# Will this change to a Trainium2 kernel pass its check?

The kernel runs 3 model parts in a row (sdxl, openelm, qwen317) on the 8 cores of one Trainium2 chip. It is written with Tile and Bass and kept as a source tree under src/, which a build step joins into one file. The check builds it, runs it in the instruction-level simulator with the race detector on, and compares the outputs with a reference. The source before the change passes.

## The change

~~~diff
--- a/src/common/fold.py
+++ b/src/common/fold.py
@@ -11,16 +11,15 @@
     for b in range(2):
         inst = s.pe.eng.matmul(pair[:, b, 0:320], s.k.t["lanes2"][:, :], row[:, 320 * b:320 * b + 320], start=alone, stop=alone)
     return s.pe.did(inst)
-def project(s, pair, lhs, w, steps, first=True, last=True):
+def project(s, pair, lhs, w, steps, first=True, last=True, banks=range(2)):
     pe, counts = s.pe, []
-    for b in range(2):
+    for b in banks:
         for i in steps:
             for c in range(2):
                 col = 640 * c + 320 * b
                 inst = pe.eng.matmul(pair[64 * c:64 * c + 64, b, 0:320], lhs(i), w(i)[:, col:col + 320],
                                      start=first and i == steps[0], stop=last and i == steps[-1])
-        if last:
-            counts.append(pe.did(inst))
+        counts.append(pe.did(inst))
     return counts
 PIECES = ((0, 3), (3, 5))
 def layer_norm(s, pair, n, gain, bias, xg, xn, st, small, stage, eps, ahead=None, beside=None):
--- a/src/schedule.py
+++ b/src/schedule.py
@@ -32,36 +32,37 @@
             send_next()
             with section(k, "sums") as s:
                 consts.make_sums(s)
-        stream.go("gate0", sent=["opS0", "opS1a", "opS1b", "ckvS"])
+        stream.go("gate0", "gate1", sent=["opS0", "opS1a", "opS1b", "ckvS"])
         cross_kv.halves(k)
         rows.first(k)
         cross.exchange_rows(k)
         cross.run(k)
-        stream.go("gate1", "up0", sent=["h2Sa", "h2Sb"])
+        stream.go("up0", "up1", sent=["h2Sa", "h2Sb"])
         cross.exchange_sums(k)
+        stream.go("down0", sent=["coS0", "coS1"])
         rows.last(k)
         ffn.gather(k)
         setup.burst(k, "small_tables", k.pool, tables.small_loads(k))
-        stream.go("up1", "down0", "down1", "e_qkv", "e_wo0", "e_wo1", "e_wo2", sent=["h3Sab"])
+        stream.go("down1", "e_qkv", "e_wo0", "e_wo1", "e_wo2", "e_gate", sent=["h3Sab"])
         ffn.run(k)
         ffn.exchange(k)
         hand_over.finish(k)
-        stream.go("e_gate", "e_up", *q("gate", 0, 2), sent=["rsS0", "rsS1", "rsS2", "rsS3a", "rsS3b"])
+        stream.go("e_up", *q("gate", 0, 4), sent=["rsS0", "rsS1", "rsS2", "rsS3a", "rsS3b"])
         with e_qkv.exchange(k):
             hand_over.run(k)
-        stream.go("e_down", *q("gate", 2, 4), sent=["e_kvS"])
+        stream.go("e_down", *q("gate", 4, 6), sent=["e_kvS"])
         hand_over.send_out(k)
         e_attn.run(k)
         e_ffn.gather(k)
-        stream.go(*q("gate", 4, 8), *q("up", 0, 5), sent=["e_hS"])
+        stream.go(*q("gate", 6, 8), *q("up", 0, 5), sent=["e_hS"])
         hand_over.store_out(k)
         with e_ffn.exchange(k):
             e_ffn.run(k)
-        stream.go(*q("up", 5, 8), *q("down", 0, 1), sent=["e_rsS0", "e_rsS1a", "e_rsS1b"])
+        stream.go(*q("up", 5, 8), sent=["e_rsS0", "e_rsS1a", "e_rsS1b"])
         q_intake.run(k)
         q_ffn.gather(k)
         q_intake.send_out(k)
-        stream.go(*q("down", 1, 4), sent=["q_hS"])
+        stream.go(*q("down", 0, 4), sent=["q_hS"])
         q_intake.store_out(k)
         q_ffn.run(k)
         q_ffn.exchange(k)
--- a/src/sdxl/cross.py
+++ b/src/sdxl/cross.py
@@ -15,100 +15,116 @@
         inst = pe.eng.transpose(view[:, i, :], t["ckH"][:, 128 * i:128 * i + 128], t["ident"][:, :])
     n = pe.did(inst)
     warm(s, 6, "rows")
-    return lambda: act.take(pe, n, t["ckT"][:], view)
+    return lambda: s.ready(act, act.take(pe, n, t["ckT"][:], view), s.k.pair[3])
 class Groups:
     def __init__(self, s):
         self.s, st = s, s.k.t["stc"]
         self.nmax, self.tot, self.inv = st[:, 0:10], st[:, 10:20], st[:, 20:30]
-        self.scored, self.exps = {}, {}
+        self.ps, self.at, self.found, self.exps, self.mixed = {}, {}, {}, {}, {}
     def blocks(self, g):
         side, first, n = GROUPS[g]
         return slice(BLOCKS * side + first, BLOCKS * side + first + n)
-    def rows(self, side, kk):
-        c, j = kk // 5, kk % 5
-        return self.s.k.t[("h2S", "h2R")[side] + "ab"[j // 3]][:, c, j % 3, :]
+    def cells(self, name, g):
+        return [self.s.k.t[name][:, b, :] for b in range(self.blocks(g).start, self.blocks(g).stop)]
     def queries(self, g, lane):
         s, t, (side, first, n) = self.s, self.s.k.t, GROUPS[g]
         ps = t.bank("cross", "queries", g).rearrange("p (b n) -> p b n", b=8)
+        rows = lambda kk: t[("h2S", "h2R")[side] + "ab"[kk % 5 // 3]][:, kk // 5, kk % 5 % 3, :]
         for b in range(n):
             for kk in TILES:
                 col = 128 * (first + b)
-                inst = s.pe.eng.matmul(ps[:, b, :], t["s_wcq"][:, kk, col:col + 128], self.rows(side, kk), start=kk == TILES[0], stop=kk == TILES[-1])
+                inst = s.pe.eng.matmul(ps[:, b, :], t["s_wcq"][:, kk, col:col + 128], rows(kk), start=kk == TILES[0], stop=kk == TILES[-1])
         return lane, lane.take(s.pe, s.pe.did(inst), t["cqT"][:, self.blocks(g), :], ps[:, 0:n, :], SCALE)
     def scores(self, g, ready):
         s, t, (_, first, n) = self.s, self.s.k.t, GROUPS[g]
         s.pe.wait(*ready)
-        ps, at = t.bank("cross", "scores", g).rearrange("p (b n) -> p b n", b=4), self.blocks(g).start
-        for b in range(n):
+        ps = self.ps[g] = t.bank("cross", "scores", g).rearrange("p (b n) -> p b n", b=4)[:, 0:n, :]
+        for b, query in enumerate(self.cells("cqT", g)):
             for p in range(2):
                 rows = slice(64 * p, 64 * p + 64)
-                inst = s.pe.eng.matmul(ps[rows, b, :], t["cqT"][rows, at + b, :], t["ckT"][rows, first + b, :], start=True, stop=True)
-        self.scored[g] = ps, s.pe.did(inst)
-    def softmax(self, g):
-        t, (_, _, n), cols = self.s.k.t, GROUPS[g], self.blocks(g)
-        ps, m = self.scored[g]
-        m = minus_max(self.s, m, ps[:, 0:n, :], self.nmax[:, cols])
-        self.exps[g] = exponentials(self.s, m, [ps[:, b, :] for b in range(n)], [t["cP"][:, b, :] for b in range(cols.start, cols.stop)],
-                                    self.nmax[:, cols], self.tot[:, cols])
+                inst = s.pe.eng.matmul(ps[rows, b, :], query[rows], t["ckT"][rows, first + b, :], start=True, stop=True)
+        self.at[g] = s.pe.did(inst)
+    def maxima(self, g):
+        self.found[g] = minus_max(self.s, self.at[g], self.ps[g], self.nmax[:, self.blocks(g)])
+    def exponentials(self, g):
+        cols, n = self.blocks(g), GROUPS[g][2]
+        self.exps[g] = exponentials(self.s, self.found[g], [self.ps[g][:, b, :] for b in range(n)], self.cells("cP", g), self.nmax[:, cols], self.tot[:, cols])
     def normalize(self, g):
-        t, cols = self.s.k.t, self.blocks(g)
-        return self.s.dve, divide(self.s, self.exps[g], [t["cP"][:, b, :] for b in range(cols.start, cols.stop)], self.tot[:, cols], self.inv[:, cols])
-    def turn(self, g, ready, lane):
-        s, t, n, cols = self.s, self.s.k.t, GROUPS[g][2], self.blocks(g)
+        cols = self.blocks(g)
+        return self.s.dve, divide(self.s, self.exps[g], self.cells("cP", g), self.tot[:, cols], self.inv[:, cols])
+    def turn(self, g, ready):
+        s, n = self.s, GROUPS[g][2]
         s.pe.wait(*ready)
-        pt = t.bank("cross", "turned", g).bitcast(BF16).rearrange("p (b n) -> p b n", b=8)
-        for b in range(n):
-            inst = s.pe.eng.transpose(pt[:, b, :], t["cP"][:, cols.start + b, :], t["ident"][:, :])
-        return lane, lane.take(s.pe, s.pe.did(inst), t["cPT"][:, cols, :], pt[:, 0:n, :])
+        self.ps[g] = s.k.t.bank("cross", "turned", g).bitcast(BF16).rearrange("p (b n) -> p b n", b=8)[:, 0:n, :]
+        for b, cell in enumerate(self.cells("cP", g)):
+            inst = s.pe.eng.transpose(self.ps[g][:, b, :], cell, s.k.t["ident"][:, :])
+        self.at[g] = s.pe.did(inst)
+    def put(self, g, lane):
+        return lane, lane.take(self.s.pe, self.at[g], self.s.k.t["cPT"][:, self.blocks(g), :], self.ps[g])
     def mix(self, g, ready, lane):
-        s, t, (_, first, n), cols = self.s, self.s.k.t, GROUPS[g], self.blocks(g)
+        s, t, (_, first, n), bank = self.s, self.s.k.t, GROUPS[g], g % 2
         s.pe.wait(*ready)
+        if bank in self.mixed:
+            s.pe.wait(*self.mixed[bank])
         mp = t.bank("cross", "mixed", g).rearrange("p (b n) -> p b n", b=8)
-        for b in range(n):
+        for b, cell in enumerate(self.cells("cPT", g)):
             for p in range(2):
                 col = 128 * (first + b) + 64 * p
-                inst = s.pe.eng.matmul(mp[64 * p:64 * p + 64, b, :], t["cvH"][:, col:col + 64], t["cPT"][:, cols.start + b, 64 * p:64 * p + 64], start=True, stop=True)
-        return lane, lane.take(s.pe, s.pe.did(inst), t["cmT"][:, cols, :], mp[:, 0:n, :])
+                inst = s.pe.eng.matmul(mp[64 * p:64 * p + 64, b, :], t["cvH"][:, col:col + 64], cell[:, 64 * p:64 * p + 64], start=True, stop=True)
+        self.mixed[bank] = lane, lane.take(s.pe, s.pe.did(inst), t["cmT"][:, self.blocks(g), :], mp[:, 0:n, :])
+        return self.mixed[bank]
 def attend(s):
     t, pe, act, dve, g = s.k.t, s.pe, s.act, s.dve, Groups(s)
-    own, theirs = t.pair_of("cross", "next"), t.pair_of("cross", "theirs")
     q = [g.queries(0, act), g.queries(1, dve)]
     s.ready(pe, pe.n, t["h2Sa"], t["h2Sb"])
     g.scores(0, q[0])
-    g.softmax(0)
-    g.scores(1, q[1])
-    g.softmax(1)
-    q += g.queries(2, dve), g.queries(3, dve)
+    g.maxima(0)
+    g.exponentials(0)
+    for i in (2, 3):
+        pe.wait(*q[i - 2])
+        q.append(g.queries(i, dve))
     s.ready(pe, pe.n, t["s_wcq"])
+    for i in (2, 3, 1):
+        g.scores(i, q[i])
+    warm(s, 2, "cross")
     for i in (2, 3):
-        g.scores(i, q[i])
-        g.softmax(i)
-    pe.wait(act, g.exps[0])
-    warm(s, 2, "cross")
-    normed = {i: g.normalize(i) for i in (0, 2, 3)}
-    put = {2: g.turn(2, normed[2], act), 3: g.turn(3, normed[3], dve)}
-    normed[1] = g.normalize(1)
-    mixed = g.mix(2, put[2], act), g.mix(3, put[3], dve)
-    put |= {0: g.turn(0, normed[0], act), 1: g.turn(1, normed[1], dve)}
-    mix, w = (lambda i: t["cmT"][:, i, :]), (lambda i: t["s_wco"][:, i % BLOCKS, :])
-    for each in mixed:
+        g.maxima(i)
+        g.exponentials(i)
+    g.turn(0, g.normalize(0))
+    warm(s, 1, "cross")
+    g.maxima(1)
+    g.exponentials(1)
+    for i in (2, 3):
+        g.turn(i, g.normalize(i))
+    put = {2: g.put(2, dve), 3: g.put(3, act)}
+    theirs = g.mix(2, put[2], dve), g.mix(3, put[3], act)
+    put[0] = g.put(0, act)
+    normed = g.normalize(1)
+    pair, mix, w = t.pair_of("cross", "theirs"), (lambda i: t["cmT"][:, i, :]), (lambda i: t["s_wco"][:, i % BLOCKS, :])
+    for each in theirs:
         pe.wait(*each)
-    counts = project(s, theirs, mix, w, range(BLOCKS, 2 * BLOCKS))
-    for b, lane in enumerate((act, dve)):
-        out = t[f"coS{b}"]
-        s.ready(lane, lane.take(pe, counts[b], out[:], theirs[:, b, 0:320]), out)
-    for i in range(2):
-        pe.wait(*mixed[i])
-    for each in [g.mix(0, put[0], act), g.mix(1, put[1], dve)]:
+    def send(b, lane):
+        n = project(s, pair, mix, w, range(BLOCKS, 2 * BLOCKS), banks=(b,))[0]
+        s.ready(lane, lane.take(pe, n, t[f"coS{b}"][:], pair[:, b, 0:320]), t[f"coS{b}"])
+    send(0, act)
+    g.turn(1, normed)
+    put[1] = g.put(1, dve)
+    own = [g.mix(0, put[0], act)]
+    send(1, dve)
+    own.append(g.mix(1, put[1], act))
+    for each in own:
         pe.wait(*each)
-    project(s, own, mix, w, range(BLOCKS), first=False, last=False)
+    project(s, t.pair_of("cross", "next"), mix, w, range(BLOCKS), first=False, last=False)
 def run(k):
+    t, others = k.t, (k.pair[0], k.pair[1], k.pair[3])
     with section(k, "cross") as s:
+        s.early(s.act, t["cqT"][:, 0, 0:1], t["cP"][:, 0, 0:1], t["stc"][:, 10:11])
+        s.early(s.dve, t["cqT"][:, 3, 0:1], t["stc"][:, 0:1])
         attend(s)
         s.finished(s.pe, "h2Ra", "h2Rb", "ckT", "cqT", "cP", "cPT", "cmT", "cvH", "s_wco", "ident", *k.pair)
         s.seal(s.act, s.dve)
-        s.finished(s.act, "stc", "cP", "cPT", "cmT", "cqT", "epsc", *k.pair)
-        s.finished(s.dve, "stc", "cP", "cPT", "cmT", "cqT", *k.pair)
+        s.finished(s.act, "stc", "cP", "cPT", "cmT", "cqT", "epsc", *others)
+        s.finished(s.dve, "stc", "cP", "cPT", "cmT", "cqT", *others)
 def exchange_rows(k):
     to_sibling(k, [(k.t["h2R" + x], k.t["h2S" + x]) for x in "ab"])
 def exchange_sums(k):
--- a/src/sdxl/ffn.py
+++ b/src/sdxl/ffn.py
@@ -24,7 +24,7 @@
                        first=steps[0] == order[0], last=steps[-1] == order[-1])
         if n:
             out[i] = q, ps, n
-    ahead = 0
+    ahead = 8 - HIDDEN
     for steps in ROWS_SENT[:-1]:
         for i in range(HIDDEN):
             product(gates, t["s_wg"], i, steps)
--- a/src/sdxl/plan.py
+++ b/src/sdxl/plan.py
@@ -6,8 +6,8 @@
              ("out0", (5, 7, 6), ("product", "spare")), ("out1", (0, 1, 3, 2), ("scores", "turned")), ("idle", (4,), ("mixed",))],
     "rows": [("sums", (0, 1), ()), ("spread", (2, 3, 4, 5), ()), ("vectors", (7,), ()), ("small", (2,), ("spread",)),
              ("turned", (3, 2), ("spread", "small")), ("keys_turned", (7,), ("vectors",)), ("next", (4, 5), ("spread",)), ("spare", (6,), ())],
-    "cross": [("next", (4, 5), ()), ("queries", (6, 7, 6, 7), ()), ("scores", (0, 1, 2, 3), ()), ("spare", (0,), ("scores",)),
-              ("turned", (0, 1, 2, 3), ("scores", "spare")), ("mixed", (6, 7, 6, 7), ("queries",)), ("theirs", (2, 3), ("turned",))],
+    "cross": [("next", (4, 5), ()), ("queries", (6, 7, 6, 7), ()), ("scores", (0, 1, 2, 3), ()), ("spare", (7,), ("queries",)),
+              ("turned", (0, 1, 2, 3), ("scores",)), ("mixed", (6, 7, 6, 7), ("queries", "spare")), ("theirs", (2, 3), ("turned",))],
     "ffn": [("spare", (7,), ()), ("ring", tuple(range(8)), ("spare",))],
     "sum": [("sums", (6, 7), ()), ("spare", (4,), ())],
 }
@@ -24,12 +24,12 @@
     ("s_wg", 0, [128, 10, 640], BF16, "s_mix", "s_ffn"),
     ("s_wu", 12800, [128, 10, 640], BF16, "s_mix", "s_ffn"),
     ("s_wdn", 111360, [128, 5, 1280], BF16, "s_mix", "s_ffn"),
-    ("stl", 132352, [128, 20], F32, "s_rows", "s_rows"),
+    ("stl", 105088, [128, 20], F32, "s_rows", "s_rows"),
     ("resid", 133376, [128, 640], F32, "s_oproj", "end"),
     ("rows6", 166912, [2, 6, 640], BF16, "setup", "s_rows"),
     ("row_down", 135936, [2, 640], BF16, "setup", "e_in"),
     ("norm4", 161792, [128, 4, 640], BF16, "s_rows", "s_rows"),
-    ("xg", 199680, [128, 640], F32, "s_rows", "s_rows"),
+    ("xg", 105472, [128, 640], F32, "s_rows", "s_rows"),
     *((f"opR{m}", 37120 + 2560 * m, [128, 1280], BF16, "s_self", "s_oproj") for m in range(2)),
     ("ckR", 141312, [128, 8, 160], BF16, "s_self", "s_rows"),
     ("cvR", 143872, [128, 8, 160], BF16, "s_self", "s_rows"),
@@ -55,18 +55,18 @@
     ("mem", 111360, [128, 2048], BF16, "setup", "s_self"),
     ("memT", 115456, [128, 16, 128], BF16, "s_self", "s_self"),
     ("ckvS", 146432, [128, 320], BF16, "s_self", "s_mix"),
-    ("ckT", 179712, [128, 5, 128], BF16, "s_rows", "s_rows"),
-    ("c_xn", 182272, [128, 640], BF16, "s_rows", "s_rows"),
+    ("ckT", 92160 + 1280, [128, 5, 128], BF16, "s_rows", "s_rows"),
+    ("c_xn", 94720, [128, 640], BF16, "s_rows", "s_rows"),
     *((f"{n}H", 90880 + 1280 * i, [128, 640], BF16, "s_oproj", "s_rows") for i, n in enumerate(("ck", "cv"))),
     *((f"h2{x}a", 85760 + 1280 * i, [128, 2, 3, 64], BF16, "s_rows", "s_rows") for i, x in enumerate("SR")),
     *((f"h2{x}b", 86528 + 1280 * i, [128, 2, 2, 64], BF16, "s_rows", "s_rows") for i, x in enumerate("SR")),
     *((f"co{x}{b}", 88320 + 640 * (2 * i + b), [128, 320], BF16, "s_rows", "s_rows") for i, x in enumerate("SR") for b in range(2)),
-    ("cqT", 186112, [128, 10, 64], BF16, "s_rows", "s_rows"),
-    ("cmT", 187392, [128, 10, 64], BF16, "s_rows", "s_rows"),
-    ("cP", 194560, [128, 10, 128], BF16, "s_rows", "s_rows"),
-    ("cPT", 197120, [128, 10, 128], BF16, "s_rows", "s_rows"),
-    ("stc", 132864, [128, 32], F32, "s_rows", "s_rows"),
-    ("f_xn", 177152, [128, 640], BF16, "s_rows", "s_rows"),
+    ("cqT", 96000, [128, 10, 64], BF16, "s_rows", "s_rows"),
+    ("cmT", 97280, [128, 10, 64], BF16, "s_rows", "s_rows"),
+    ("cP", 98560, [128, 10, 128], BF16, "s_rows", "s_rows"),
+    ("cPT", 101120, [128, 10, 128], BF16, "s_rows", "s_rows"),
+    ("stc", 103680, [128, 32], F32, "s_rows", "s_rows"),
+    ("f_xn", 103808, [128, 640], BF16, "s_rows", "s_rows"),
     ("h3Sab", 139776, [128, 2, 3, 64], BF16, "s_rows", "s_ag"),
     ("h3Sc", 140544, [128, 2, 2, 64], BF16, "s_rows", "s_ag"),
     ("hid", 187392, [128, 5, 512], BF16, "s_ffn", "s_ffn"),
--- a/src/sdxl/rows.py
+++ b/src/sdxl/rows.py
@@ -47,16 +47,17 @@
         def ahead():
             add_partial(s, again, last=False)
             warm(s, 3, "rows")
+        s.ready(s.dve, copied, k.pair[3])
         norm(s, sums, n, 0, t["c_xn"], (t["h2Sa"], t["h2Sb"]), ahead=ahead, beside=lambda: cross.turn_keys(s, copied))
         s.finished(s.pe, "opR0", "opR1", "sumF", "xr", "turnX", "rows6", "lanes2", "ident", "pair2", "ckH", "c_xn", "stl", "vstage1", *k.pair)
         s.seal(s.act, s.dve)
-        s.finished(s.act, "stl", "epsc", "norm4", "ckT", *k.pair)
-        s.finished(s.dve, "norm4", "xg", "vecs1", "stl", "c_xn", *k.pair)
+        s.finished(s.act, "stl", "epsc", "norm4", "ckT", *k.pair[1:3])
+        s.finished(s.dve, "norm4", "xg", "vecs1", "stl", "c_xn", *k.pair[0:3])
 def last(k):
     t = k.t
     with section(k, "rows_end") as s:
         sums, counts = t.pair_of("rows", "next"), []
-        warm(s, 6, "rows")
+        warm(s, 2, "rows")
         for b in range(2):
             counts.append(s.pe.did(s.pe.eng.matmul(sums[:, b, 0:320], t["ident"][:, :], t[f"coR{b}"][:], start=False, stop=True)))
         norm(s, sums, counts, 1, t["f_xn"], (t["h3Sab"], t["h3Sc"]))
~~~

## Review

Nothing has been printed yet apart from the change itself, which moves tiles in src/sdxl/plan.py, reorders src/sdxl/cross.py and shifts the stream.go groups in src/schedule.py. Which files does the source tree hold, so that the placement and the section waits can be opened?

~~~text
$ wc -l src/*
     1 src/NAME
   206 src/build.py
    43 src/common/arena.py
    13 src/common/banks.py
   110 src/common/consts.py
    51 src/common/exchange.py
    60 src/common/fold.py
    18 src/common/kernel.py
    34 src/common/matmul.py
    63 src/common/order.py
    21 src/common/outputs.py
    11 src/common/peers.py
    28 src/common/quarter.py
    27 src/common/setup.py
    16 src/common/softmax.py
    32 src/common/stream.py
     6 src/common/warm.py
    14 src/main.py
    63 src/openelm/attn.py
     6 src/openelm/config.py
    60 src/openelm/ffn.py
    37 src/openelm/hand_over.py
    14 src/openelm/loads.py
    47 src/openelm/plan.py
    64 src/openelm/qkv.py
    19 src/openelm/rows.py
    29 src/openelm/tables.py
     4 src/qwen317/config.py
   105 src/qwen317/ffn.py
    36 src/qwen317/intake.py
    14 src/qwen317/loads.py
    23 src/qwen317/plan.py
    68 src/schedule.py
   124 src/sdxl/attn.py
    10 src/sdxl/config.py
   115 src/sdxl/cross.py
    38 src/sdxl/cross_kv.py
    82 src/sdxl/ffn.py
    53 src/sdxl/ln1.py
    22 src/sdxl/loads.py
    77 src/sdxl/plan.py
    56 src/sdxl/qkv.py
    68 src/sdxl/rows.py
  1988 total
~~~

The listing gave 43 entries, among them src/sdxl/plan.py with 77 lines and src/common/order.py with 63. Which byte ranges and lifetimes does src/sdxl/plan.py give to every tile around 85760 to 108000, where the change moves the cross tiles?

~~~text
$ cat -n src/sdxl/plan.py | sed -n '1,77p'
1	from src.common.arena import F32, BF16
2	BANKS = {
3	    "ln1": [("turned", (0, 1, 2), ()), ("vectors", (7,), ()), ("spare", (6,), ())],
4	    "qkv": [("spare", (6,), ()), ("k", (4, 5), ()), ("v", (7, 0), ()), ("q", (1, 2), ()), ("last", (3,), ()), ("mem", (4, 5), ("k",))],
5	    "attn": [("scores", (0, 1), ()), ("turned", (2, 3), ()), ("mixed", (4, 4, 4), ()), ("spare", (7,), ()), ("product", (6,), ()),
6	             ("out0", (5, 7, 6), ("product", "spare")), ("out1", (0, 1, 3, 2), ("scores", "turned")), ("idle", (4,), ("mixed",))],
7	    "rows": [("sums", (0, 1), ()), ("spread", (2, 3, 4, 5), ()), ("vectors", (7,), ()), ("small", (2,), ("spread",)),
8	             ("turned", (3, 2), ("spread", "small")), ("keys_turned", (7,), ("vectors",)), ("next", (4, 5), ("spread",)), ("spare", (6,), ())],
9	    "cross": [("next", (4, 5), ()), ("queries", (6, 7, 6, 7), ()), ("scores", (0, 1, 2, 3), ()), ("spare", (0,), ("scores",)),
10	              ("turned", (0, 1, 2, 3), ("scores", "spare")), ("mixed", (6, 7, 6, 7), ("queries",)), ("theirs", (2, 3), ("turned",))],
11	    "ffn": [("spare", (7,), ()), ("ring", tuple(range(8)), ("spare",))],
12	    "sum": [("sums", (6, 7), ()), ("spare", (4,), ())],
13	}
14	REGIONS = [
15	    ("s_wq", 0, [128, 10, 320], BF16, "setup", "s_self"),
16	    ("s_wk", 6400, [128, 10, 320], BF16, "setup", "s_self"),
17	    ("s_wv", 12800, [128, 10, 320], BF16, "setup", "s_self"),
18	    ("s_wckv", 19200, [128, 2, 16, 160], BF16, "setup", "s_self"),
19	    ("s_wo", 29440, [128, 3, 1280], BF16, "setup", "s_self"),
20	    ("opS0", 47360, [128, 1280], BF16, "s_self", "s_mix"),
21	    *((f"opS1{c}", 49920 + 1280 * i, [128, 640], BF16, "s_self", "s_mix") for i, c in enumerate("ab")),
22	    ("s_wcq", 60160, [128, 10, 640], BF16, "setup", "s_rows"),
23	    ("s_wco", 72960, [128, 5, 1280], BF16, "setup", "s_rows"),
24	    ("s_wg", 0, [128, 10, 640], BF16, "s_mix", "s_ffn"),
25	    ("s_wu", 12800, [128, 10, 640], BF16, "s_mix", "s_ffn"),
26	    ("s_wdn", 111360, [128, 5, 1280], BF16, "s_mix", "s_ffn"),
27	    ("stl", 132352, [128, 20], F32, "s_rows", "s_rows"),
28	    ("resid", 133376, [128, 640], F32, "s_oproj", "end"),
29	    ("rows6", 166912, [2, 6, 640], BF16, "setup", "s_rows"),
30	    ("row_down", 135936, [2, 640], BF16, "setup", "e_in"),
31	    ("norm4", 161792, [128, 4, 640], BF16, "s_rows", "s_rows"),
32	    ("xg", 199680, [128, 640], F32, "s_rows", "s_rows"),
33	    *((f"opR{m}", 37120 + 2560 * m, [128, 1280], BF16, "s_self", "s_oproj") for m in range(2)),
34	    ("ckR", 141312, [128, 8, 160], BF16, "s_self", "s_rows"),
35	    ("cvR", 143872, [128, 8, 160], BF16, "s_self", "s_rows"),
36	    ("h3Ra", 146432, [128, 8, 192], BF16, "s_ag", "s_ffn"),
37	    ("h3Rb", 149504, [128, 8, 192], BF16, "s_ag", "s_ffn"),
38	    ("h3Rc", 152576, [128, 8, 256], BF16, "s_ag", "s_ffn"),
39	    ("rsRa", 156672, [128, 3840], BF16, "s_rs", "e_in"),
40	    ("rsRb", 164352, [128, 1280], BF16, "s_rs", "e_in"),
41	    ("y0R", 166912, [128, 8, 640], BF16, "s_ffn", "end"),
42	    *((f"x{j}", 156672 + 2560 * j, [128, 1280], BF16, "setup", "s_self") for j in range(2)),
43	    *((f"xn{j}", 161792 + 2560 * j, [128, 1280], BF16, "s_self", "s_self") for j in range(2)),
44	    ("st1", 132608, [128, 64], F32, "s_self", "s_self"),
45	    ("st2", 132864, [128, 30], F32, "s_self", "s_self"),
46	    ("hT", 177152, [128, 10, 256], BF16, "s_self", "s_self"),
47	    *((name, a, [128, 2, 256], BF16, "s_self", "s_self") for name, a in (("qT", 187392), ("kTo", 188928), ("kTr", 190464))),
48	    *((name, a, [64, 256], BF16, "s_self", "s_self") for name, a in (("qT2", 188416), ("kTo2", 189952), ("kTr2", 191488))),
49	    ("vo", 192000, [128, 2, 320], BF16, "s_self", "s_self"),
50	    ("vr", 193280, [128, 2, 320], BF16, "s_self", "s_self"),
51	    ("P", 194560, [128, 4, 512], BF16, "s_self", "s_self"),
52	    ("PT", 198656, [128, 3, 4, 256], BF16, "s_self", "s_self"),
53	    ("mixS", 52480, [128, 3, 256], BF16, "setup", "s_self"),
54	    ("xr", 204800, [128, 640], BF16, "setup", "s_oproj"),
55	    ("mem", 111360, [128, 2048], BF16, "setup", "s_self"),
56	    ("memT", 115456, [128, 16, 128], BF16, "s_self", "s_self"),
57	    ("ckvS", 146432, [128, 320], BF16, "s_self", "s_mix"),
58	    ("ckT", 179712, [128, 5, 128], BF16, "s_rows", "s_rows"),
59	    ("c_xn", 182272, [128, 640], BF16, "s_rows", "s_rows"),
60	    *((f"{n}H", 90880 + 1280 * i, [128, 640], BF16, "s_oproj", "s_rows") for i, n in enumerate(("ck", "cv"))),
61	    *((f"h2{x}a", 85760 + 1280 * i, [128, 2, 3, 64], BF16, "s_rows", "s_rows") for i, x in enumerate("SR")),
62	    *((f"h2{x}b", 86528 + 1280 * i, [128, 2, 2, 64], BF16, "s_rows", "s_rows") for i, x in enumerate("SR")),
63	    *((f"co{x}{b}", 88320 + 640 * (2 * i + b), [128, 320], BF16, "s_rows", "s_rows") for i, x in enumerate("SR") for b in range(2)),
64	    ("cqT", 186112, [128, 10, 64], BF16, "s_rows", "s_rows"),
65	    ("cmT", 187392, [128, 10, 64], BF16, "s_rows", "s_rows"),
66	    ("cP", 194560, [128, 10, 128], BF16, "s_rows", "s_rows"),
67	    ("cPT", 197120, [128, 10, 128], BF16, "s_rows", "s_rows"),
68	    ("stc", 132864, [128, 32], F32, "s_rows", "s_rows"),
69	    ("f_xn", 177152, [128, 640], BF16, "s_rows", "s_rows"),
70	    ("h3Sab", 139776, [128, 2, 3, 64], BF16, "s_rows", "s_ag"),
71	    ("h3Sc", 140544, [128, 2, 2, 64], BF16, "s_rows", "s_ag"),
72	    ("hid", 187392, [128, 5, 512], BF16, "s_ffn", "s_ffn"),
73	    ("gel", 192512, [128, 2, 512], BF16, "s_ffn", "s_ffn"),
74	    *((f"rsS{m}", 194560 + 2560 * m, [128, 1280], BF16, "s_ffn", "s_rs") for m in range(3)),
75	    *((f"rsS3{c}", 202240 + 1280 * i, [128, 640], BF16, "s_ffn", "s_rs") for i, c in enumerate("ab")),
76	    ("y0", 204800, [128, 640], BF16, "e_in", "end"),
77	]
~~~

src/sdxl/plan.py lines 14 to 76 show no sdxl tile between cvH's end (line 60) and mem at 111360 (line 55), so the new places of ckT, c_xn, cqT, cmT, cP, cPT, stc, f_xn, stl and xg are free there. Which openelm tiles does src/openelm/plan.py put on the same bytes, and from which stage on?

~~~text
$ cat -n src/openelm/plan.py | sed -n '1,47p'
1	from src.common.arena import F32, BF16
2	BANKS = {
3	    "e_intake": [("picked", (0,), ()), ("small", (1,), ()), ("turned", (2,), ()), ("spare", (7,), ())],
4	    "e_qkv": [("products", (4, 5), ()), ("kv_turned", (3,), ()), ("q_turned", (6,), ())],
5	    "e_attn": [("scores", (0, 1, 2), ()), ("turned", (3, 4, 5), ()), ("values", (6,), ()), ("spare", (7,), ()), ("mixed", (6,), ("values",)),
6	               ("sums", (0,), ("scores",)), ("small", (1,), ("scores",)), ("rows_turned", (2,), ("scores",))],
7	    "e_ffn": [("spare", (7,), ()), ("ring", tuple(range(8)), ("spare",))],
8	    "e_sum": [("sums", (0,), ()), ("spare", (4,), ())],
9	}
10	REGIONS = [
11	    ("e_wq", 25600, [128, 12, 768], BF16, "s_ag", "e_in"),
12	    ("e_wkv", 44032, [128, 2, 12, 192], BF16, "s_ag", "e_in"),
13	    ("e_wo", 53248, [128, 6, 1536], BF16, "s_ag", "e_attn"),
14	    ("e_wg", 71680, [128, 12, 448], BF16, "s_ag", "e_ffn"),
15	    ("e_wu", 82432, [128, 12, 448], BF16, "s_rs", "e_ffn"),
16	    ("e_wdn", 93184, [128, 4, 1536], BF16, "s_ag", "e_ffn"),
17	    ("e_tab", 207360, [96, 4, 5, 32], F32, "s_ffn", "e_in"),
18	    ("e_mask", 209920, [128, 256], BF16, "s_ffn", "e_attn"),
19	    ("e_cs", 210688, [96, 2, 32], BF16, "s_ag", "s_ffn"),
20	    ("e_g", 210816, [96, 2, 64], BF16, "s_ag", "s_ffn"),
21	    ("e_iq", 211072, [128, 1], F32, "s_ag", "s_ffn"),
22	    ("e_ik", 206080, [128, 256], BF16, "s_ffn", "s_ffn"),
23	    ("kvR", 139776, [128, 8, 3, 32], BF16, "e_kv", "e_attn"),
24	    *((f"e_hR{c}", 150528 + 2048 * i, [128, 8, 128], BF16, "e_ag", "e_ffn") for i, c in enumerate("abc")),
25	    ("e_rsRa", 156672, [128, 1536], BF16, "e_rs", "q_in"),
26	    ("e_rsRb", 159744, [128, 1536], BF16, "e_rs", "q_in"),
27	    ("y1R", 61440, [128, 8, 384], BF16, "e_ffn", "end"),
28	    ("ste", 132352, [128, 32], F32, "e_in", "q_in"),
29	    ("e_xn", 177152, [128, 384], BF16, "e_in", "e_attn"),
30	    ("e_hT", 178176, [128, 12, 32], BF16, "e_in", "e_in"),
31	    ("e_q5", 179200, [96, 5, 64], F32, "e_in", "e_in"),
32	    ("e_tmp", 180480, [96, 4, 5, 32], F32, "e_in", "e_in"),
33	    ("e_rot", 183040, [96, 6, 64], BF16, "e_in", "e_in"),
34	    ("e_kvS", 183808, [128, 96], BF16, "e_in", "e_kv"),
35	    ("e_qT", 184064, [64, 3, 128], BF16, "e_in", "e_attn"),
36	    ("e_v", 184832, [128, 3, 2, 64], BF16, "e_attn", "e_attn"),
37	    ("e_P", 185600, [128, 3, 256], BF16, "e_attn", "e_attn"),
38	    ("e_sq", 187392, [96, 5, 64], F32, "e_in", "e_in"),
39	    ("e_PT", 187392, [128, 3, 2, 128], BF16, "e_attn", "e_attn"),
40	    ("e_mT", 188928, [128, 6, 32], BF16, "e_attn", "e_attn"),
41	    ("e_hS", 189440, [128, 12, 32], BF16, "e_attn", "e_ag"),
42	    ("e_hid", 190208, [128, 4, 256], BF16, "e_ffn", "e_ffn"),
43	    ("e_sil", 192512, [128, 2, 256], BF16, "e_ffn", "e_ffn"),
44	    ("e_rsS0", 194560, [128, 1536], BF16, "e_ffn", "e_rs"),
45	    *((f"e_rsS1{c}", 197632 + 1536 * i, [128, 768], BF16, "e_ffn", "e_rs") for i, c in enumerate("ab")),
46	    ("y1", 200704, [128, 384], BF16, "q_in", "end"),
47	]
~~~

In src/openelm/plan.py e_wdn (93184-105472) is a later alias. The change uses s.ready, s.early, s.finished and s.seal, whose meaning no line so far has shown. What does src/common/order.py make each of them wait for or increment?

~~~text
$ cat -n src/common/order.py | sed -n '1,63p'
1	from contextlib import contextmanager
2	from concourse import mybir
3	class Lane:
4	    def __init__(self, name, eng, sem):
5	        self.name, self.eng, self.sem = name, eng, sem
6	        self.start()
7	    def start(self):
8	        self.n, self.seen = 0, {}
9	    def did(self, inst):
10	        inst.then_inc(self.sem, 1)
11	        self.n += 1
12	        return self.n
13	    def wait(self, lane, n=None):
14	        n = lane.n if n is None else n
15	        if self.seen.get(lane.name, 0) < n:
16	            self.eng.wait_ge(lane.sem, n)
17	            self.seen[lane.name] = n
18	    def copy(self, out, src, scale=None):
19	        if self.name == "act":
20	            return self.did(self.eng.copy(out, src) if scale is None else self.eng.activation(out, src, mybir.ActivationFunctionType.Copy, scale=scale))
21	        if scale is None:
22	            return self.did(self.eng.tensor_copy(out, src))
23	        return self.did(self.eng.tensor_scalar(out=out, in0=src, scalar1=scale, scalar2=None, op0=mybir.AluOpType.mult))
24	    def take(self, pe, n, out, src, scale=None):
25	        self.wait(pe, n)
26	        return self.copy(out, src, scale)
27	class Section:
28	    def __init__(self, k, done):
29	        self.k, self.done, self.last, self.sealed = k, done, [], []
30	        self.pe, self.act, self.dve, self.pool = (k.lanes[n] for n in ("pe", "act", "dve", "pool"))
31	        for lane in k.lanes.values():
32	            lane.start()
33	    def ready(self, lane, n, *tensors):
34	        self.done.setdefault((lane.sem, n), []).extend(t[:] for t in tensors)
35	    def finished(self, lane, *tensors):
36	        self.last.append((lane, [self.k.t[t] if isinstance(t, str) else t for t in tensors]))
37	    def early(self, lane, *parts):
38	        for part in parts:
39	            if lane.name == "act":
40	                lane.did(lane.eng.copy(part, self.k.t["epsc"][0:part.shape[0], 0:1]))
41	            else:
42	                lane.did(lane.eng.memset(part, 0.0))
43	        lane.wait(lane)
44	    def touch(self, bank, *tensors):
45	        for t in tensors:
46	            col = self.k.t[t][:, 0, 0:1]
47	            self.pe.eng.matmul(bank[0:1, 0:1], col, col, start=True, stop=True)
48	    def seal(self, *lanes):
49	        self.sealed += lanes
50	    def close(self):
51	        for lane in self.sealed:
52	            mark = self.k.t["seal_" + lane.name]
53	            lane.did(lane.eng.copy(mark[:], self.k.t["epsc"][0:1, 0:1]) if lane.name == "act" else lane.eng.memset(mark[:], 0.0))
54	            self.finished(lane, mark)
55	        for lane, tensors in self.last:
56	            self.ready(lane, lane.n, *tensors)
57	@contextmanager
58	def section(k, name):
59	    done = {}
60	    with k.tc.tile_critical(name=name, done=done):
61	        s = Section(k, done)
62	        yield s
63	        s.close()
~~~

src/common/order.py lines 13 to 56 show that ready and finished record tensors under a lane's semaphore and count in a done table, that early writes parts and waits on its own lane, and that Lane.wait skips counts already seen. What do the old lines of src/sdxl/cross.py show for GROUPS, TILES, turn_keys and the engine that takes each bank?

~~~text
$ cat -n src/sdxl/cross.py | sed -n '1,62p'
1	from src.common.arena import BF16
2	from src.common.exchange import to_sibling
3	from src.common.fold import project
4	from src.common.order import section
5	from src.common.softmax import divide, exponentials, minus_max
6	from src.common.warm import warm
7	from src.sdxl.config import BLOCKS, ROWS_SENT, SCALE
8	GROUPS = ((0, 0, 3), (0, 3, 2), (1, 0, 3), (1, 3, 2))
9	TILES = [kk for piece in (ROWS_SENT[0] + ROWS_SENT[1], ROWS_SENT[2]) for kk in piece]
10	def turn_keys(s, free):
11	    t, pe, act = s.k.t, s.pe, s.act
12	    pe.wait(s.dve, free)
13	    view = t.bank("rows", "keys_turned").bitcast(BF16).rearrange("p (k n) -> p k n", k=8)[:, 0:BLOCKS, :]
14	    for i in range(BLOCKS):
15	        inst = pe.eng.transpose(view[:, i, :], t["ckH"][:, 128 * i:128 * i + 128], t["ident"][:, :])
16	    n = pe.did(inst)
17	    warm(s, 6, "rows")
18	    return lambda: act.take(pe, n, t["ckT"][:], view)
19	class Groups:
20	    def __init__(self, s):
21	        self.s, st = s, s.k.t["stc"]
22	        self.nmax, self.tot, self.inv = st[:, 0:10], st[:, 10:20], st[:, 20:30]
23	        self.scored, self.exps = {}, {}
24	    def blocks(self, g):
25	        side, first, n = GROUPS[g]
26	        return slice(BLOCKS * side + first, BLOCKS * side + first + n)
27	    def rows(self, side, kk):
28	        c, j = kk // 5, kk % 5
29	        return self.s.k.t[("h2S", "h2R")[side] + "ab"[j // 3]][:, c, j % 3, :]
30	    def queries(self, g, lane):
31	        s, t, (side, first, n) = self.s, self.s.k.t, GROUPS[g]
32	        ps = t.bank("cross", "queries", g).rearrange("p (b n) -> p b n", b=8)
33	        for b in range(n):
34	            for kk in TILES:
35	                col = 128 * (first + b)
36	                inst = s.pe.eng.matmul(ps[:, b, :], t["s_wcq"][:, kk, col:col + 128], self.rows(side, kk), start=kk == TILES[0], stop=kk == TILES[-1])
37	        return lane, lane.take(s.pe, s.pe.did(inst), t["cqT"][:, self.blocks(g), :], ps[:, 0:n, :], SCALE)
38	    def scores(self, g, ready):
39	        s, t, (_, first, n) = self.s, self.s.k.t, GROUPS[g]
40	        s.pe.wait(*ready)
41	        ps, at = t.bank("cross", "scores", g).rearrange("p (b n) -> p b n", b=4), self.blocks(g).start
42	        for b in range(n):
43	            for p in range(2):
44	                rows = slice(64 * p, 64 * p + 64)
45	                inst = s.pe.eng.matmul(ps[rows, b, :], t["cqT"][rows, at + b, :], t["ckT"][rows, first + b, :], start=True, stop=True)
46	        self.scored[g] = ps, s.pe.did(inst)
47	    def softmax(self, g):
48	        t, (_, _, n), cols = self.s.k.t, GROUPS[g], self.blocks(g)
49	        ps, m = self.scored[g]
50	        m = minus_max(self.s, m, ps[:, 0:n, :], self.nmax[:, cols])
51	        self.exps[g] = exponentials(self.s, m, [ps[:, b, :] for b in range(n)], [t["cP"][:, b, :] for b in range(cols.start, cols.stop)],
52	                                    self.nmax[:, cols], self.tot[:, cols])
53	    def normalize(self, g):
54	        t, cols = self.s.k.t, self.blocks(g)
55	        return self.s.dve, divide(self.s, self.exps[g], [t["cP"][:, b, :] for b in range(cols.start, cols.stop)], self.tot[:, cols], self.inv[:, cols])
56	    def turn(self, g, ready, lane):
57	        s, t, n, cols = self.s, self.s.k.t, GROUPS[g][2], self.blocks(g)
58	        s.pe.wait(*ready)
59	        pt = t.bank("cross", "turned", g).bitcast(BF16).rearrange("p (b n) -> p b n", b=8)
60	        for b in range(n):
61	            inst = s.pe.eng.transpose(pt[:, b, :], t["cP"][:, cols.start + b, :], t["ident"][:, :])
62	        return lane, lane.take(s.pe, s.pe.did(inst), t["cPT"][:, cols, :], pt[:, 0:n, :])
~~~

The old cross.py is needed beside its helpers, since the changed attend relies on what minus_max, exponentials and divide wait for. Which engine and which counts do those helpers of src/common/softmax.py use?

~~~text
$ cat -n src/common/softmax.py | sed -n '1,16p'
1	from src.common.kernel import Act, Alu, AX
2	def minus_max(s, n, ps, out):
3	    s.dve.wait(s.pe, n)
4	    return s.dve.did(s.dve.eng.tensor_reduce(out=out, in_=ps, axis=AX.X, op=Alu.max, negate=True))
5	def exponentials(s, n, ps, P, nmax, tot):
6	    s.act.wait(s.dve, n)
7	    for b, (src, out) in enumerate(zip(ps, P)):
8	        n = s.act.did(s.act.eng.activation(out, src, Act.Exp, bias=nmax[:, b:b + 1], accum_out=tot[:, b:b + 1]))
9	    return n
10	def divide(s, n, P, tot, inv):
11	    dve = s.dve
12	    dve.wait(s.act, n)
13	    dve.wait(dve, dve.did(dve.eng.reciprocal(inv, tot)))
14	    for b, out in enumerate(P):
15	        n = dve.did(dve.eng.tensor_scalar(out=out, in0=out, scalar1=inv[:, b:b + 1], scalar2=None, op0=Alu.mult))
16	    return n
~~~

The new lines of rows.first mark pair3 ready on dve at the count called copied, and the final marks of act and dve drop it, while that of pe keeps it. What does src/sdxl/rows.py do with copied, with pair3 and with the norm that follows?

~~~text
$ cat -n src/sdxl/rows.py | sed -n '1,68p'
1	from src.common.consts import turn_vectors
2	from src.common.fold import add_row, halves, layer_norm, start_from, turn
3	from src.common.order import section
4	from src.common.warm import warm
5	from src.sdxl import cross
6	from src.sdxl.config import EPS
7	def norm(s, sums, n, i, xn, pieces, **shadow):
8	    t = s.k.t
9	    n = layer_norm(s, sums, n, t["norm4"][:, 2 * i, :], t["norm4"][:, 2 * i + 1, :], t["xg"], xn, t["stl"], t.bank("rows", "small"), "rows", EPS, **shadow)
10	    n = turn(s, xn, [(s.dve, m) for m in n], [x[:].rearrange("p c j n -> p j c n") for x in pieces], t.banks("rows", "turned"))
11	    for lane, m, x in zip((s.act, s.dve), n, pieces):
12	        s.ready(lane, m, x)
13	def spread(s):
14	    t, put = s.k.t, []
15	    for i in range(4):
16	        pair, lane = t.pair_of("rows", "spread", i % 2), (s.dve, s.act)[i % 2]
17	        if i == 2:
18	            warm(s, 4, "rows", cut=2)
19	        if i > 1:
20	            s.pe.wait(*put[i - 2])
21	        n = add_row(s, pair, t["rows6"][:, 2 + i, :], alone=True)
22	        put.append((lane, lane.take(s.pe, n, halves(t["norm4"][:, i, :]), pair[:, :, 0:320])))
23	    copied = turn_vectors(s, 1, t.bank("rows", "vectors"))()
24	    warm(s, 2, "rows", cut=2)
25	    s.pe.wait(*put[2])
26	    s.pe.wait(*put[3])
27	    return copied
28	def add_partial(s, pair, last=True):
29	    t, counts = s.k.t, []
30	    for m in range(2):
31	        for b in range(2):
32	            for c in range(2):
33	                col = 640 * c + 320 * b
34	                inst = s.pe.eng.matmul(pair[64 * c:64 * c + 64, b, 0:320], t["sumF"][:, m].rearrange("p h e t -> p (h e t)"), t[f"opR{m}"][:, col:col + 320], start=False, stop=last and m == 1)
35	            if m:
36	                counts.append(s.pe.did(inst))
37	    return counts
38	def first(k):
39	    t = k.t
40	    with section(k, "rows") as s:
41	        sums, again = t.pair_of("rows", "sums"), t.pair_of("rows", "next")
42	        start_from(s, sums, t["xr"], t["turnX"], t["rows6"][:, 0, :])
43	        copied = spread(s)
44	        start_from(s, again, t["xr"], t["turnX"], t["rows6"][:, 0, :])
45	        add_row(s, again, t["rows6"][:, 1, :])
46	        n = add_partial(s, sums)
47	        def ahead():
48	            add_partial(s, again, last=False)
49	            warm(s, 3, "rows")
50	        norm(s, sums, n, 0, t["c_xn"], (t["h2Sa"], t["h2Sb"]), ahead=ahead, beside=lambda: cross.turn_keys(s, copied))
51	        s.finished(s.pe, "opR0", "opR1", "sumF", "xr", "turnX", "rows6", "lanes2", "ident", "pair2", "ckH", "c_xn", "stl", "vstage1", *k.pair)
52	        s.seal(s.act, s.dve)
53	        s.finished(s.act, "stl", "epsc", "norm4", "ckT", *k.pair)
54	        s.finished(s.dve, "norm4", "xg", "vecs1", "stl", "c_xn", *k.pair)
55	def last(k):
56	    t = k.t
57	    with section(k, "rows_end") as s:
58	        sums, counts = t.pair_of("rows", "next"), []
59	        warm(s, 6, "rows")
60	        for b in range(2):
61	            counts.append(s.pe.did(s.pe.eng.matmul(sums[:, b, 0:320], t["ident"][:, :], t[f"coR{b}"][:], start=False, stop=True)))
62	        norm(s, sums, counts, 1, t["f_xn"], (t["h3Sab"], t["h3Sc"]))
63	        s.dve.did(s.dve.eng.tensor_copy(halves(t["resid"][:]), sums[:, :, 0:320]))
64	        warm(s, 6, "rows")
65	        s.finished(s.pe, "coR0", "coR1", "ident", "pair2", "f_xn", "stl", *k.pair[1:])
66	        s.seal(s.act)
67	        s.finished(s.act, "stl", "epsc", k.pair[1])
68	        s.finished(s.dve, "resid", "norm4", "xg", "stl", "f_xn", *k.pair[1:3])
~~~

cross.py, softmax.py and rows.py were read: act takes pair3 in rows.first at the ckT copy, and dve takes it at the vectors copy named copied. What does the variable ahead control in src/sdxl/ffn.py, and does its new start 8 - HIDDEN let a product enter a ring bank whose earlier reader has not been waited for?

~~~text
$ cat -n src/sdxl/ffn.py | sed -n '1,80p'
1	from src.common.banks import Banks
2	from src.common.consts import make_orders, vec
3	from src.common.exchange import all_gather, pieces_to_owners, send_groups
4	from src.common.fold import start_from
5	from src.common.kernel import Act
6	from src.common.matmul import accumulate, gated, partial_sums
7	from src.common.order import section
8	from src.common.warm import warm
9	from src.openelm import tables
10	from src.sdxl.config import HIDDEN, ROWS_SENT
11	def pieces(t):
12	    return [(m, 0, t[f"rsS{m}"]) for m in range(3)] + [(3, 0, t["rsS3a"]), (3, 640, t["rsS3b"])]
13	def up(s, banks):
14	    t, rows = s.k.t, {}
15	    for name, tiles_ in zip(("h3Ra", "h3Rb", "h3Rc"), ROWS_SENT):
16	        view = t[name][:].rearrange("p r (k m t) -> p k m r t", k=len(tiles_), m=4)
17	        rows |= {kk: view[:, i] for i, kk in enumerate(tiles_)}
18	    gates, ups, done, order = {}, {}, {-2: 0, -1: 0}, list(rows)
19	    def product(out, w, i, steps=order):
20	        if steps[0] == order[0]:
21	            out[i] = banks.take()
22	        q, ps = out[i]
23	        n = accumulate(s, ps, lambda kk: w[:, kk, 128 * i:128 * i + 128], lambda kk: rows[kk], steps,
24	                       first=steps[0] == order[0], last=steps[-1] == order[-1])
25	        if n:
26	            out[i] = q, ps, n
27	    ahead = 0
28	    for steps in ROWS_SENT[:-1]:
29	        for i in range(HIDDEN):
30	            product(gates, t["s_wg"], i, steps)
31	            if i < ahead:
32	                product(ups, t["s_wu"], i, steps)
33	    def hidden(i):
34	        done[i] = gated(s, banks, gates[i], ups[i], t["gel"][:, i % 2, :], done[i - 2], t["hid"][:, i, :], Act.Gelu_apprx_tanh,
35	                        vec(s.k, "sdxl_b_gate", i), vec(s.k, "sdxl_b_up", i))
36	    for i in range(HIDDEN):
37	        product(gates, t["s_wg"], i, ROWS_SENT[-1])
38	        if i < ahead:
39	            product(ups, t["s_wu"], i, ROWS_SENT[-1])
40	            hidden(i)
41	    for i in range(ahead, HIDDEN):
42	        product(ups, t["s_wu"], i)
43	        hidden(i)
44	    return {i: (s.dve, done[i]) for i in range(HIDDEN)}
45	def run(k):
46	    t = k.t
47	    with section(k, "sdxl_ffn") as s:
48	        s.act.eng.preload_act_table(Act.Gelu_apprx_tanh)
49	        warm(s, 12, "ffn")
50	        make_orders(s)
51	        tables.make(s)
52	        banks = Banks(s, "ffn")
53	        ready = up(s, banks)
54	        partial_sums(s, banks, lambda i, m: t["hid"][:, i, 128 * m:128 * m + 128], lambda i: t["s_wdn"][:, i, :], range(HIDDEN), ready,
55	                     pieces(t), (s.dve, s.act, s.act))
56	        s.finished(s.pe, "ident", "h3Ra", "h3Rb", "h3Rc", "s_wg", "s_wu", "s_wdn", "hid")
57	        s.finished(s.act, "gel", "vecs1", *k.pair)
58	        s.finished(s.dve, "gel", "hid", "vecs1", *k.pair)
59	def gather(k):
60	    t, flat = k.t, "p j n -> p (j n)"
61	    all_gather(k, [(t[name][:], t["h3Sab"][:, c].rearrange(flat)) for c, name in enumerate(("h3Ra", "h3Rb"))] +
62	                  [(t["h3Rc"][:], t["h3Sc"][:].rearrange("p c j n -> p (c j n)"))], apart=True)
63	def exchange(k):
64	    t = k.t
65	    send_groups(k, pieces_to_owners([(t["rsRa"], [(1280 * m, t[f"rsS{m}"]) for m in range(3)]), (t["rsRb"], [(0, t["rsS3a"]), (640, t["rsS3b"])])]))
66	def finish(s):
67	    t, p = s.k.t, s.k.t.pair_of("sum", "sums")
68	    def add(m, b, name, at):
69	        for c in range(2):
70	            lanes = slice(64 * c + 32 * (m // 2), 64 * c + 32 * (m // 2) + 32)
71	            col = at + 640 * c + 320 * b
72	            inst = s.pe.eng.matmul(p[lanes, b, 0:320], t["sumE"][:, m % 2].rearrange("p e t -> p (e t)"), t[name][:, col:col + 320], start=False, stop=m % 2 == 1)
73	        return inst
74	    start_from(s, p, t["resid"], t["identf"], t["row_down"])
75	    warm(s, 1, "sum")
76	    for b in range(2):
77	        for m in (0, 2, 1):
78	            add(m, b, "rsRa", 1280 * m)
79	    warm(s, 1, "sum")
80	    for b, lane in enumerate((s.act, s.dve)):
~~~

src/sdxl/ffn.py lines 19 to 43 show that ahead makes up products share the first passes with gate products, each on a bank from banks.take, with hidden called earlier for i below ahead. When does src/common/banks.py let take reuse a bank, and what does it do past the eighth?

~~~text
$ cat -n src/common/banks.py | sed -n '1,13p'
1	class Banks:
2	    def __init__(self, s, stage):
3	        order = s.k.t.uses[stage]["ring"]
4	        self.s, self.order, self.i, self.free = s, list(order), 0, {}
5	    def take(self):
6	        q = self.order[self.i % len(self.order)]
7	        self.i += 1
8	        if q in self.free:
9	            self.s.pe.wait(*self.free[q])
10	        return q, self.s.k.pair[q // 2][:, q % 2, :]
11	    def read(self, q, lane, n):
12	        self.free[q] = (lane, n)
13	        return lane, n
~~~

The take of banks.py is only half of the ring's guard; a bank's reader is recorded by read, and src/sdxl/ffn.py hands the banks to gated and partial_sums. Which counts do they pass in src/common/matmul.py, and on which engines?

~~~text
$ cat -n src/common/matmul.py | sed -n '1,34p'
1	from src.common.kernel import Alu
2	def accumulate(s, ps, lhs, rhs, steps, first=True, last=True, ready=None):
3	    steps = list(steps)
4	    for i in steps:
5	        if ready:
6	            s.pe.wait(*ready[i])
7	        inst = s.pe.eng.matmul(ps, lhs(i), rhs(i), start=first and i == steps[0], stop=last and i == steps[-1])
8	    return s.pe.did(inst) if last else None
9	def gated(s, banks, gate, up, tmp, free, out, func, gate_bias=None, up_bias=None):
10	    act, dve, (gq, gp, g), (uq, up_, u) = s.act, s.dve, gate, up
11	    act.wait(s.pe, g)
12	    act.wait(dve, free)
13	    a = act.did(act.eng.activation(tmp, gp, func, **({} if gate_bias is None else dict(bias=gate_bias))))
14	    dve.wait(s.pe, u)
15	    dve.wait(act, a)
16	    if up_bias is None:
17	        n = dve.did(dve.eng.tensor_tensor(out=out, in0=up_, in1=tmp, op=Alu.mult))
18	    else:
19	        n = dve.did(dve.eng.scalar_tensor_tensor(out=out, in0=up_, scalar=up_bias, in1=tmp, op0=Alu.add, op1=Alu.mult))
20	    if banks:
21	        banks.read(gq, act, a)
22	        banks.read(uq, dve, n)
23	    return n
24	def partial_sums(s, banks, lhs, w, steps, ready, pieces, lanes):
25	    for m, c0, out in pieces:
26	        used = {}
27	        for n, a in enumerate(range(0, out.shape[-1], 512)):
28	            width = min(512, out.shape[-1] - a)
29	            q, ps = banks.take()
30	            c = accumulate(s, ps[:, 0:width], lambda i: lhs(i, m), lambda i: w(i)[:, c0 + a:c0 + a + width], steps, ready=ready)
31	            lane = lanes[n % len(lanes)]
32	            used[lane.name] = banks.read(q, lane, lane.take(s.pe, c, out[:, a:a + width], ps[:, 0:width]))
33	        for lane, c in used.values():
34	            s.ready(lane, c, out)
~~~

ahead is 8 - HIDDEN, so by banks.py and matmul.py the gates and the ups ahead fill the eight ring banks; take waits on free for the ninth. Does turn_vectors in src/common/consts.py read pair3's bank on dve alone, up to the count that rows.first calls copied?

~~~text
$ cat -n src/common/consts.py | sed -n '80,110p'
80	    pool.did(pool.eng.tensor_copy(t["pickQ"][:, :].rearrange("p (q t) -> p q t", q=4), identf[:, :].rearrange("p (q e) -> p q e", q=4)[:, :, 0:16]))
81	    s.finished(pool, identf, t["pickQ"])
82	def small_loads(k, group):
83	    out, stage = [], k.t[f"vstage{group}"]
84	    for name, (a, _) in places(group).items():
85	        _, rows, width, _ = VECTORS[name]
86	        out.append((stage, stage[0:rows, a:a + width], k.ins[name].rearrange("(r n) -> r n", r=rows)))
87	    return out
88	def turn_vectors(s, group, bank):
89	    t, ps, last = s.k.t, bank.bitcast(BF16), 0
90	    for name, (a, b) in places(group).items():
91	        _, rows, width, tiles = VECTORS[name]
92	        for i in range(tiles):
93	            col = b + rows * i
94	            inst = s.pe.eng.transpose(ps[:, 8 * last:8 * last + rows], t[f"vstage{group}"][0:rows, a + i:a + width:tiles], t["ident"][0:rows, 0:rows])
95	            last += 1
96	    m = s.pe.did(inst)
97	    def copy():
98	        s.dve.wait(s.pe, m)
99	        n, last = 0, 0
100	        for name, (a, b) in places(group).items():
101	            _, rows, width, tiles = VECTORS[name]
102	            src = ps[:, 8 * last:8 * (last + tiles)].rearrange("p (i n) -> p i n", n=8)[:, :, 0:rows]
103	            n = s.dve.did(s.dve.eng.tensor_copy(t[f"vecs{group}"][:, b:b + rows * tiles].rearrange("p (i n) -> p i n", n=rows), src))
104	            last += tiles
105	        return n
106	    return copy
107	def vec(k, name, i=0, n=1):
108	    group = VECTORS[name][0]
109	    col = places(group)[name][1]
110	    return k.t[f"vecs{group}"][:, col + i:col + i + n]
~~~

src/common/consts.py lines 97 to 105 show that dve alone copies the vectors out of the bank and that copied is its last count, which closes the early mark of pair3 on dve. src/openelm/plan.py places e_wdn over bytes that cPT, stc, f_xn and stl now dirty. Who reads or clears e_wdn, and on which partitions?

~~~text
$ grep -rnE 'e_wdn|e_hid|e_wd|HID_LAST|\[64:128, 3|0:64, 3' src
src/openelm/tables.py:18:    s.dve.did(s.dve.eng.memset(t["e_wdn"][64:128, 3, :], 0.0))
src/openelm/tables.py:19:    s.finished(s.dve, t["e_wdn"])
src/openelm/plan.py:16:    ("e_wdn", 93184, [128, 4, 1536], BF16, "s_ag", "e_ffn"),
src/openelm/plan.py:42:    ("e_hid", 190208, [128, 4, 256], BF16, "e_ffn", "e_ffn"),
src/openelm/ffn.py:26:        done[a] = gated(s, banks, gate, up_, t["e_sil"][:, a % 2, :], done[a - 2], t["e_hid"][:, a, :], Act.Silu)
src/openelm/ffn.py:29:                       t["e_hid"][0:64, last, :], Act.Silu)
src/openelm/ffn.py:38:        s.dve.did(s.dve.eng.memset(t["e_hid"][64:128, len(ROWS) - 1, :], 0.0))
src/openelm/ffn.py:41:        partial_sums(s, banks, lambda a, m: t["e_hid"][:, a, 128 * m:128 * m + 128], lambda a: t["e_wdn"][:, a, :], range(len(ROWS)), ready,
src/openelm/ffn.py:43:        s.finished(s.pe, "ident", "e_hRa", "e_hRb", "e_hRc", "e_wg", "e_wu", "e_wdn", "e_hid")
src/openelm/ffn.py:45:        s.finished(s.dve, "e_sil", "e_hid", *k.pair)
src/openelm/loads.py:13:    out["e_down"] = [(t["e_wdn"], t["e_wdn"][:, 0:3, :], tiles(w[0:384, :])), (t["e_wdn"], t["e_wdn"][0:64, 3, :], w[384:448, :])]
~~~

src/openelm/loads.py line 13 loads e_wdn's fourth slice on partitions 0 to 63 only. The grep put the clearing of that slice's partitions 64 to 127 at src/openelm/tables.py line 18, on dve and listed as finished at line 19; src/sdxl/ffn.py line 51 calls tables.make, but the function around line 18 was not opened, so its moment stays likely. Does the check on the changed kernel confirm that the moved tiles, the new cross order and the early marks stay ordered?

## Verdict

1. The change moves cross and rows tiles to 93440-108032, reorders attend, narrows pair marks, regroups loads and interleaves ffn products.
2. Memory: the sdxl and openelm REGIONS tables show no overlapping lifetime. Later e_wdn (93184-105472) is an alias, ordered through the finished lists. The clearing of e_wdn (tables.py 18) likely runs inside the sdxl ffn, after rows.last; the function around that line was not opened.
3. Pair marks: in rows.first dve leaves pair3 at copied (consts.py 97-105) and act at the ckT copy. In cross pair2 is touched by PE matmuls only. These marks are true.
4. Cross banks: scores of group 3 waits for the dve take of bank 7 before the first warm. Each turn follows a normalize that waited for exponentials. mix waits for put and for the earlier mixed take, and each project half waits for put 2 or 3 through mix.
5. Queues: walking the pe, act and dve orders gives no cycle; put 3 precedes mix 3, and normalize 1 precedes turn 1.
6. Stream: e_wg overwrites s_wcq and s_wco, marked in cross.
7. ffn: ahead is 8 - HIDDEN, so the gates and the ups ahead take eight banks; the ninth take waits on free, set by hidden 0.
8. The heaviest risk, e_wdn's cleared rows being overwritten by moved tiles, is likely closed. The outcome is a pass.

Forecast: passes.

## The check

~~~text
tile_stack_sdxl_openelm_qwen317.py: 41 modules, 1841 lines
Relative error of output 0 in the simulator: 4.930e-03
Relative error of output 1 in the simulator: 6.267e-03
Relative error of output 2 in the simulator: 7.393e-03
1 passed
~~~

## What the pass rests on

The check passed with output errors of 4.930e-03, 6.267e-03 and 7.393e-03, but it does not show why. Does the race detector judge two accesses by waits that order them or by their simulated times, which decides whether a removed wait in attend would show?

~~~text
$ grep -rnE 'RaceCondition|race detector|race_detect' docs
(library or docs, not printed)
~~~

The docs grep showed that memories/02-psum.md lines 189 and 206 treat accesses of two engines to one PSUM bank and quadrant as a conflict if nothing orders them, under the name PsumBankConflict. Which lines of the changed cross.py hold the wait before queries of groups 2 and 3, and do they occur once?

~~~text
$ grep -rnE 'pe\.wait|queries\(|scores\(|warm\(' src/sdxl/cross.py
12:    pe.wait(s.dve, free)
17:    warm(s, 6, "rows")
29:    def queries(self, g, lane):
38:    def scores(self, g, ready):
40:        s.pe.wait(*ready)
57:        s.pe.wait(*ready)
66:        s.pe.wait(*ready)
68:            s.pe.wait(*self.mixed[bank])
78:    q = [g.queries(0, act), g.queries(1, dve)]
80:    g.scores(0, q[0])
84:        pe.wait(*q[i - 2])
85:        q.append(g.queries(i, dve))
88:        g.scores(i, q[i])
89:    warm(s, 2, "cross")
94:    warm(s, 1, "cross")
105:        pe.wait(*each)
116:        pe.wait(*each)
~~~

The grep showed line 84 of cross.py, pe.wait(*q[i - 2]), ahead of queries at line 85, while scores of group 1 come at line 88. With that wait gone, does the check report an unordered access to bank 7 between PE and dve?

Line 84 of cross.py, pe.wait(*q[i - 2]), guards bank 7 of pair3. Queries of group 1 fill that bank and dve takes it into cqT; queries of group 3 fill it again. For group 0 the scores have already waited for the act take, but scores of group 1 now come after queries of group 3, so line 84 is the wait that orders the dve take before the refill. Without it the PE matmuls of group 3 start with nothing ordering them behind the dve read of bank 7, and the check should report a race.

~~~diff
--- a/src/sdxl/cross.py
+++ b/src/sdxl/cross.py
@@ -81,7 +81,6 @@
     g.maxima(0)
     g.exponentials(0)
     for i in (2, 3):
-        pe.wait(*q[i - 2])
         q.append(g.queries(i, dve))
     s.ready(pe, pe.n, t["s_wcq"])
     for i in (2, 3, 1):
~~~

A data race: the race detector likely reports RaceCondition or PsumBankConflict between a PE matmul of queries for group 3 and the dve take of group 1 on bank 7, in src/sdxl/cross.py.

~~~text
tile_stack_sdxl_openelm_qwen317.py: 41 modules, 1840 lines
E   concourse.bass_interp.WorkerRaceCondition: Worker process crashed during simulation: 1 (exit code 1), 2 (exit code 1), 3 (exit code 1), 4 (exit code 1), 5 (exit code 1), 6 (exit code 1)
E   Worker 1 raised bass_rust.PsumBankConflict: PSUM bank conflict (core 0): PE WRITE(pair3) and the earlier DVE READ(pair3) both use PSUM bank 7, partitions 0-31, and nothing orders them: the earlier instruction is DVE instruction #90 and engine PE is only synchronized with DVE instructions through #87. Two engines may not access one 2048-byte PSUM bank within the same 32-partition quadrant at the same time, reads included and whether or not their bytes overlap (here partitions 0-127 on DVE and 0-127 on PE): the bank is one single-ported RAM per partition and the hardware does not arbitrate. On trn2 the NEFF runs to completion and NRT reports TRAINIUM_NC_ERROR_TYPE_PSUM_COLLISION (NRT_EXEC_COMPLETED_WITH_ERR, code 1004), a colliding read can return corrupted data and a colliding Activation or DVE write is mostly dropped; measured for every pairing of a PE write, an Activation read or write and a DVE read or write in one block, clean across quadrants and across banks. Order the two with a semaphore wait, or put them on different banks. (neuron-cc's scheduler fences such pairs, in a p
E   Prior Instruction I-4488 : DVE TensorScalarPtr wait:S[DMAHOSTGEN1_88]>=48 out=[dt.bfloat16@timed_kernel/cqT_174_set+192:[[640, 128], [1, 128]]] in=[dt.float32@pair3_set+512:[[1024, 128], [1, 128]], 0.125] op0=AluOpType.mult reverse0=False op1=AluOpType.bypass reverse1=False apply_transpose=False is_tensor_scalar_addr=False is_scalar_tensor_tensor=False is_tensor_tensor_scan=False negate_second_output=False  update:S[lane_dve]++1 layer=timed_kernel
E   Current Instruction I-4534 :  PE Matmult out=[dt.float32@pair3_set+512:[[1024, 128], [1, 64]]] in=[dt.bfloat16@timed_kernel/h2Ra_167_set:[[384, 128], [1, 64]], dt.bfloat16@timed_kernel/s_wcq_119_set+384:[[6400, 128], [1, 128]]] start_tensor_calc=True stop_tensor_calc=False tile_size=(128, 128) tile_position=(0, 0)  layer=timed_kernel
E   Prior READ AP: PhysicalAccessPattern(ap=[[1024, 128], [1, 128]], offset=512, dtype=dt.float32, dynamic_ap_info=None, memref='pair3', memsetref='pair3_set', shape_register=None, bass_ap=None)
E   Current WRITE AP: PhysicalAccessPattern(ap=[[1024, 128], [1, 64]], offset=512, dtype=dt.float32, dynamic_ap_info=None, memref='pair3', memsetref='pair3_set', shape_register=None, bass_ap=None)
E   Prior Instruction Traceback:
E     File "test_sim_stack_sdxl_openelm_qwen317.py", line 1161, in test_tile_stack_sdxl_openelm_qwen317
E       _rtest()
E     File "test_sim_stack_sdxl_openelm_qwen317.py", line 867, in test_tile_stack_sdxl_openelm_qwen317
E       _ret = tile_stack_sdxl_openelm_qwen317_kernel(tc, ins, outs)
E     File "src/main.py:14, in tile_stack_sdxl_openelm_qwen317_kernel
E       schedule__run(common_kernel__Kernel(tc, ins, outs, schedule__STEPS))
E     File "src/schedule.py:39, in schedule__run
E       sdxl_cross__run(k)
E     File "src/sdxl/cross.py:122, in sdxl_cross__run
E       sdxl_cross__attend(s)
E     File "src/sdxl/cross.py:78, in sdxl_cross__attend
E       q = [g.queries(0, act), g.queries(1, dve)]
E     File "src/sdxl/cross.py:37, in queries
E       return lane, lane.take(s.pe, s.pe.did(inst), t["cqT"][:, self.blocks(g), :], ps[:, 0:n, :], sdxl_config__SCALE)
E     File "src/common/order.py:26, in take
E       return self.copy(out, src, scale)
E     File "src/common/order.py:23, in copy
E       return self.did(self.eng.tensor_scalar(out=out, in0=src, scalar1=scale, scalar2=None, op0=common_order__mybir.AluOpType.mult))
E   Current Instruction Traceback:
E     File "test_sim_stack_sdxl_openelm_qwen317.py", line 1161, in test_tile_stack_sdxl_openelm_qwen317
E       _rtest()
E     File "test_sim_stack_sdxl_openelm_qwen317.py", line 867, in test_tile_stack_sdxl_openelm_qwen317
E       _ret = tile_stack_sdxl_openelm_qwen317_kernel(tc, ins, outs)
E     File "src/main.py:14, in tile_stack_sdxl_openelm_qwen317_kernel
E       schedule__run(common_kernel__Kernel(tc, ins, outs, schedule__STEPS))
E     File "src/schedule.py:39, in schedule__run
E       sdxl_cross__run(k)
E     File "src/sdxl/cross.py:122, in sdxl_cross__run
E       sdxl_cross__attend(s)
E     File "src/sdxl/cross.py:84, in sdxl_cross__attend
E       q.append(g.queries(i, dve))
E     File "src/sdxl/cross.py:36, in queries
E       inst = s.pe.eng.matmul(ps[:, b, :], t["s_wcq"][:, kk, col:col + 128], rows(kk), start=kk == sdxl_cross__TILES[0], stop=kk == sdxl_cross__TILES[-1])
E   (The other workers' errors are in this exception's `raised`, and on stderr.)
1 failed
~~~

## Why

In src/sdxl/cross.py, queries of groups 1 and 3 share bank 7 of pair3. The change puts scores of group 1, whose wait on q[1] used to precede the refill, behind queries of group 3. Line 84, pe.wait(*q[i - 2]), now makes PE wait on lane_dve for dve's take of group 1 before that refill. With line 84 removed, worker 1 raised PsumBankConflict: nothing ordered PE's write to bank 7 behind dve's earlier read. The runs do not isolate the moved tiles, the pair marks, the regrouped loads, ffn's ahead or the rest of attend's new order.

In this kernel, queries of group 3 refilled bank 7 without a conflict where PE had first waited for dve's take of group 1, through scores before the change and through line 84 after it, and conflicted with neither wait ahead.

Read before the verdict: src/sdxl/plan.py:1-77, src/openelm/plan.py:1-47, src/common/order.py:1-63, src/sdxl/cross.py:1-62, src/common/softmax.py:1-16, src/sdxl/rows.py:1-68, src/sdxl/ffn.py:1-80, src/common/banks.py:1-13, src/common/matmul.py:1-34, src/common/consts.py:80-110.
